# Will this change to a Trainium2 kernel pass its check?

The kernel runs 4 model parts in a row (deberta, vae, musicgen, opt350) on the 8 cores of one Trainium2 chip. It is written with Tile and Bass and kept as a source tree under src/, which a build step joins into one file. The check builds it, runs it in the instruction-level simulator with the race detector on, and compares the outputs with a reference. The source before the change passes.

## The change

~~~diff
--- a/src/common/softmax.py
+++ b/src/common/softmax.py
@@ -3,23 +3,25 @@
 LOWEST = -3.0e38
 def soften(k, s, scores, p, small, scale, ready, masked=None):
     nc, dve, act = k.nc, s.dve, s.act
-    top, neg, total, inv = (small[:, i, :] for i in range(4))
-    source = []
+    col = lambda i, h: small[:, i, h:h + 1]
+    exps = []
     for h, ps in enumerate(scores):
         dve.after(s.pe, ready[h])
         if masked:
             mask, work = masked
-            dve.up(nc.vector.tensor_tensor_reduce(work[:, h, :], ps, mask, 1.0, LOWEST, ALU.add, ALU.max, top[:, h:h + 1]))
-            source.append(work[:, h, :])
+            source = work[:, h, :]
+            dve.up(nc.vector.tensor_tensor_reduce(source, ps, mask, 1.0, LOWEST, ALU.add, ALU.max, col(0, h)))
         else:
-            dve.up(nc.vector.tensor_reduce(top[:, h:h + 1], ps, mybir.AxisListType.X, ALU.max))
-            source.append(ps)
-    dve.after(dve)
-    act.after(dve, dve.up(nc.vector.tensor_scalar(neg, top, -scale, None, ALU.mult)))
-    for h, ps in enumerate(source):
-        n = act.up(nc.scalar.activation(p[:, h, :], ps, ACT.Exp, bias=neg[:, h:h + 1], scale=scale, accum_out=total[:, h:h + 1]))
-    dve.after(act, n)
-    dve.up(nc.vector.reciprocal(inv, total))
-    dve.after(dve)
-    return [dve.up(nc.vector.tensor_scalar(p[:, h, :], p[:, h, :], inv[:, h:h + 1], None, ALU.mult)) for h in range(len(scores))]
+            source = ps
+            dve.up(nc.vector.tensor_reduce(col(0, h), ps, mybir.AxisListType.X, ALU.max))
+        dve.after(dve)
+        act.after(dve, dve.up(nc.vector.tensor_scalar(col(1, h), col(0, h), -scale, None, ALU.mult)))
+        exps.append(act.up(nc.scalar.activation(p[:, h, :], source, ACT.Exp, bias=col(1, h), scale=scale, accum_out=col(2, h))))
+    steps = []
+    for h, n in enumerate(exps):
+        dve.after(act, n)
+        dve.up(nc.vector.reciprocal(col(3, h), col(2, h)))
+        dve.after(dve)
+        steps.append(dve.up(nc.vector.tensor_scalar(p[:, h, :], p[:, h, :], col(3, h), None, ALU.mult)))
+    return steps
 
~~~

## Review

The change splits soften in src/common/softmax.py into per-head steps with separate waits on DVE and ACT. This look asks which files use soften, and where the helpers up and after are defined in src.

~~~text
$ grep -rnE 'soften|def (up|after)|softmax' src
src/musicgen/attention.py:3:from src.common.softmax import soften
src/musicgen/attention.py:30:    finished = soften(k, s, scores, m.p, m.soft, SCALE, at, (k.consts.causal32, m.s) if masked else None)
src/schedule.py:44:def after_norm(k, m, e):
src/common/section.py:5:    def up(self, inst, by=1):
src/common/section.py:9:    def after(self, other, n=None):
src/common/softmax.py:4:def soften(k, s, scores, p, small, scale, ready, masked=None):
~~~

The grep gave one caller, src/musicgen/attention.py line 30, and the definitions of up and after in src/common/section.py lines 5 and 9. This look asks how up increments and how after waits, and which engine and semaphore each section holds.

~~~text
$ cat -n src/common/section.py | sed -n '1,60p'
1	ENGINES = ("tensor", "scalar", "vector", "gpsimd", "sync")
2	class Steps:
3	    def __init__(self, engine, sem, done):
4	        self.engine, self.sem, self.done, self.n = engine, sem, done, 0
5	    def up(self, inst, by=1):
6	        inst.then_inc(self.sem, by)
7	        self.n += by
8	        return self.n
9	    def after(self, other, n=None):
10	        if n != 0:
11	            self.engine.wait_ge(other.sem, other.n if n is None else n)
12	    def last(self, *tensors):
13	        assert self.n, "nothing counted yet"
14	        self.done.setdefault((self.sem, self.n), []).extend(t if hasattr(t, "space") and hasattr(t, "ap") and not hasattr(t, "alloc_name") else t[:] for t in tensors)
15	class Sections:
16	    def __init__(self, tc, nc, sets=2):
17	        self.tc, self.nc, self.turn = tc, nc, 0
18	        self.sets = [{e: tc.alloc_semaphore(f"step_{e}_{i}") for e in ENGINES[:4]} for i in range(sets)]
19	        self.dma = {}
20	    def open(self, name, dma=()):
21	        sems = self.sets[self.turn % len(self.sets)]
22	        self.turn += 1
23	        for d in dma:
24	            if d not in self.dma:
25	                self.dma[d] = self.tc.alloc_semaphore(f"dma_{d}")
26	        return Section(self, name, sems, {d: self.dma[d] for d in dma})
27	class Section:
28	    def __init__(self, owner, name, sems, dma):
29	        self.done = {}
30	        self.guard = owner.tc.tile_critical(name=name, done=self.done)
31	        nc = owner.nc
32	        self.pe, self.act, self.dve, self.pool = (Steps(getattr(nc, e), sems[e], self.done) for e in ENGINES[:4])
33	        self.dma = {d: Steps(nc.sync, sem, self.done) for d, sem in dma.items()}
34	    def __enter__(self):
35	        self.guard.__enter__()
36	        return self
37	    def __exit__(self, *error):
38	        return self.guard.__exit__(*error)
~~~

This look asks how src/musicgen/attention.py builds scores and at, passes m.p and m.soft, and uses the counts returned in finished.

~~~text
$ cat -n src/musicgen/attention.py | sed -n '1,70p'
1	from concourse import mybir
2	from src.common import rows
3	from src.common.softmax import soften
4	from src.common.warm import keep_warm
5	from src.musicgen.config import KB, SCALE, T
6	ALU, ACT = mybir.AluOpType, mybir.ActivationFunctionType
7	def project(k, s, m, ready, jobs):
8	    nc = k.nc
9	    for a in range(KB):
10	        s.pe.after(*ready[a])
11	        for bank, w, out, rowwise in jobs:
12	            lhsT, rhs = (m.hT[:, a, :], m.w[w][:, a, :]) if rowwise else (m.w[w][:, a, :], m.hT[:, a, :])
13	            mm = nc.tensor.matmul(k.arena.bank(bank)[:, 0:T], lhsT, rhs, start=a == 0, stop=a == KB - 1)
14	            if a == KB - 1:
15	                s.pe.up(mm)
16	    for i, (bank, w, out, rowwise) in enumerate(jobs):
17	        e = s.dve if i % 2 == 0 else s.act
18	        e.after(s.pe, s.pe.n - len(jobs) + 1 + i)
19	        copy = nc.vector.tensor_copy if i % 2 == 0 else nc.scalar.copy
20	        yield e, e.up(copy(out[:], k.arena.bank(bank)[:, 0:T]))
21	def attend(k, s, m, kT, v, mix, masked, kept):
22	    nc, bank = k.nc, k.arena.bank
23	    pe, dve = s.pe, s.dve
24	    heads = [slice(64 * h, 64 * h + 64) for h in range(2)]
25	    for step in kept[:2]:
26	        pe.after(*step)
27	    scores = [bank(4 + h)[:, 0:T] for h in range(2)]
28	    at = [pe.up(nc.tensor.matmul(scores[h], m.qT[rows_, :], kT[rows_, :], start=True, stop=True)) for h, rows_ in enumerate(heads)]
29	    keep_warm(k, 7, 6)
30	    finished = soften(k, s, scores, m.p, m.soft, SCALE, at, (k.consts.causal32, m.s) if masked else None)
31	    ps = k.arena.bank_bf(6)[:, 0:2 * T].rearrange("p (h t) -> p h t", h=2)
32	    for step in kept[2:]:
33	        pe.after(*step)
34	    for h in range(2):
35	        pe.after(dve, finished[h])
36	        mm = nc.tensor.transpose(ps[:, h, :], m.p[:, h, :], k.consts.eye[:])
37	    dve.after(pe, pe.up(mm))
38	    pe.after(dve, dve.up(nc.vector.tensor_copy(m.pT[:], ps)))
39	    for h, rows_ in enumerate(heads):
40	        mm = nc.tensor.matmul(bank(7)[rows_, 0:T], v[:, rows_], m.pT[:, h, :], start=True, stop=True)
41	    dve.after(pe, pe.up(mm))
42	    dve.up(nc.vector.tensor_copy(mix[:], bank(7)[:, 0:T]))
43	def project_out(k, s, m, got, w, warm=8):
44	    nc, steps = k.nc, []
45	    for n in range(2):
46	        cols = slice(512 * n, 512 * n + 512)
47	        for r in range(8):
48	            mm = nc.tensor.matmul(k.arena.bank(n), got[:, r, :], m.w[w][:, r, cols], start=r == 0, stop=r == 7)
49	        s.dve.after(s.pe, s.pe.up(mm))
50	        steps.append((s.dve, s.dve.up(nc.vector.tensor_tensor(m.x[:, cols], m.x[:, cols], k.arena.bank(n), ALU.add))))
51	    keep_warm(k, 7, warm)
52	    return steps
53	def normed(k, s, m, which, ready, then=None):
54	    cut = 128 * rows.SPLIT
55	    parts = [(m.x[:, c], m.xn[:, c]) for c in (slice(0, cut), slice(cut, 1024))]
56	    sources = [(m.x[:, 512 * i:512 * i + 512], step) for i, step in enumerate(ready)]
57	    return turned(k, s, m, which, rows.normalize(k, s, sources, parts, m.small, then))
58	def turned(k, s, m, which, parts, same=False):
59	    return rows.turn(k, s, m.xn, m.hT, k.mp.span("g_" + which, KB), k.mp.span("b_" + which, KB), parts, (0, 1), same)
60	def finish(k, s, m, pe, dve, act):
61	    s.pe.last(m.xn, m.hT, k.consts.eye, k.arena.psum, *pe)
62	    s.dve.last(m.x, m.xn, m.hT, m.small, k.mp.cols, k.arena.psum, *dve)
63	    s.act.last(m.x, m.xn, m.hT, m.small, k.mp.cols, k.consts.eps, k.arena.psum, *act)
64	def to_itself(k, m, source):
65	    nc = k.nc
66	    with k.sections.open("m_self") as s:
67	        parts = rows.normalize(k, s, [(source[:], None)], [(source[:], m.xn[:, 0:512])], m.small)
68	        ready = turned(k, s, m, "a", parts, same=True)
69	        kept = list(project(k, s, m, ready, ((2, "q", m.qT, False), (3, "k", m.kT, False), (6, "v", m.v, True))))
70	        for half in range(2):
~~~

In section.py lines 5 to 11, up adds to the engine's own semaphore and after waits for a count; attention.py line 30 passes m.p, m.soft, m.s. Head 0's exponential may now run while head 1's maximum is written, so sharing between those tiles counts. This look asks where they are placed.

~~~text
$ grep -rnE 'soft\b|"(p|s|pT|soft|small)"|m\.(s|p|pT)\b|causal32|\b(p|s|pT)=' src
src/deberta/layer.py:26:    near = out[0:256, :].rearrange("(p r t) c -> p t r c", p=2, r=8)
src/deberta/layer.py:27:    far = out[256:1280, :].rearrange("(a p b t) c -> p b t a c", a=4, p=2, b=2)
src/deberta/load.py:25:    up = k.ins["deberta_w_up"][:, :].rearrange("(a p) c -> p a c", p=128)
src/musicgen/layer.py:19:        x.scatter(3, m.got_rows[:], m.part[:], "R (S p) c -> S (R p) c", p=16)
src/musicgen/plan.py:33:        self.soft = at("m_soft", [128, 4, 2], F32, o + 7_520)
src/musicgen/attention.py:30:    finished = soften(k, s, scores, m.p, m.soft, SCALE, at, (k.consts.causal32, m.s) if masked else None)
src/musicgen/attention.py:36:        mm = nc.tensor.transpose(ps[:, h, :], m.p[:, h, :], k.consts.eye[:])
src/musicgen/attention.py:38:    pe.after(dve, dve.up(nc.vector.tensor_copy(m.pT[:], ps)))
src/musicgen/attention.py:40:        mm = nc.tensor.matmul(bank(7)[rows_, 0:T], v[:, rows_], m.pT[:, h, :], start=True, stop=True)
src/musicgen/attention.py:74:        s.pe.last(m.xn, m.hT, k.consts.eye, k.arena.psum, m.w["q"], m.w["k"], m.w["v"], m.qT, m.kT, m.v, m.p, m.pT)
src/musicgen/attention.py:75:        s.dve.last(source, m.xn, m.hT, m.small, k.mp.cols, k.arena.psum, m.qT, m.v, m.s, m.p, m.pT, m.soft, m.mix[0], k.consts.all32)
src/musicgen/attention.py:76:        s.act.last(m.hT, m.small, k.mp.cols, k.consts.eps, k.arena.psum, m.kT, m.s, m.p, m.soft)
src/musicgen/attention.py:83:        finish(k, s, m, (m.w["o"], m.w["cq"], m.got[0], m.qT, m.ckT, m.cv, m.p, m.pT),
src/musicgen/attention.py:84:               (m.qT, m.p, m.pT, m.soft, m.mix[1]), (m.p, m.soft))
src/vae/layer.py:9:            k.stream.load(w, (w[:], k.ins["vae_w_" + n][:, :, :].rearrange("j (a p) c -> p j a c", p=128)))
src/common/stream.py:14:        self.load(tensor, (tensor[:], source.rearrange("(a p) c -> p a c", p=128)))
~~~

The grep placed m_soft as [128, 4, 2] F32 at offset o + 7_520 in src/musicgen/plan.py line 33, and gave no placement for m.p or m.s. This look asks for the offsets and sizes of all tiles in that plan, so overlap of p with s can be worked out.

~~~text
$ cat -n src/musicgen/plan.py | sed -n '1,43p'
1	from src.common.arena import BF, F32
2	from src.common.map import MUSICGEN_DOWN, MUSICGEN_WEIGHTS, MUSICGEN_WORK
3	from src.musicgen.config import DIM, HB, HID, KB, MB, MEM, T, TAIL
4	class Plan:
5	    def __init__(self, arena):
6	        at, o = arena.place, MUSICGEN_WEIGHTS
7	        self.w = {n: at(f"m_w_{n}", [128, KB, 128], BF, o + 2_048 * i) for i, n in enumerate(("q", "k", "v", "cq"))}
8	        o += 8_192
9	        self.w |= {n: at(f"m_w_{n}", [128, MB, 128], BF, o + 1_536 * i) for i, n in enumerate(("ck", "cv"))}
10	        o += 3_072
11	        self.w |= {n: at(f"m_w_{n}", [128, KB, DIM], BF, o + 16_384 * i) for i, n in enumerate(("o", "co"))}
12	        o += 32_768
13	        self.w["up"] = at("m_w_up", [128, KB, HID], BF, o)
14	        self.mem = at("m_mem", [128, MEM], BF, o + 8_192)
15	        self.memT = at("m_memT", [128, MB, T], BF, o + 9_728)
16	        self.ckT = at("m_ckT", [128, T], BF, o + 11_264)
17	        self.cv = at("m_cv", [128, 128], BF, o + 11_520)
18	        self.w["down"] = at("m_w_down", [128, HB, DIM], BF, MUSICGEN_DOWN)
19	        o = MUSICGEN_WORK
20	        self.x = at("m_x", [T, DIM], F32, o)
21	        self.xn = at("m_xn", [T, DIM], BF, o + 4_096)
22	        self.hT = at("m_hT", [128, KB, T], BF, o + 6_144)
23	        o += 8_192
24	        self.qT = at("m_qT", [128, T], BF, o)
25	        self.kT = at("m_kT", [128, T], BF, o + 256)
26	        self.v = at("m_v", [128, 128], BF, o + 512)
27	        self.s = at("m_s", [T, 2, T], F32, o + 768)
28	        self.p = at("m_p", [T, 2, T], BF, o + 1_792)
29	        self.pT = at("m_pT", [T, 2, T], BF, o + 2_304)
30	        self.mix = [at(f"m_mix{i}", [128, T], BF, o + 2_816 + 256 * i) for i in range(2)]
31	        self.got = [at(f"m_got{i}", [128, 8, T], BF, o + 3_328 + 2_048 * i) for i in range(2)]
32	        self.small = at("m_small", [128, 24], F32, o + 7_424)
33	        self.soft = at("m_soft", [128, 4, 2], F32, o + 7_520)
34	        o += 7_552
35	        self.hid = at("m_hid", [128, HB, T], BF, o)
36	        self.part = at("m_part", [T, DIM], BF, o + 1_024)
37	        self.tail = at("m_tail", [128, KB, TAIL], BF, o + 3_072)
38	        self.got_tail = at("m_got_tail", [128, 8, KB * TAIL], BF, o + 3_456)
39	        self.xT_tail = at("m_xT_tail", [128, KB, TAIL], F32, o + 6_528)
40	        o += 7_296
41	        self.got_rows = at("m_got_rows", [128, DIM], BF, o)
42	        self.y2_mine = at("m_y2_mine", [16, DIM], BF, MUSICGEN_WORK + 6_144)
43	        self.y2 = at("m_y2", [128, DIM], BF, MUSICGEN_WORK + 4_096)
~~~

The plan imports from src/common/arena.py, and attention.py takes its score banks from k.arena.bank, banks 4 and 5 in line 27. This look asks how bank numbers map to bytes of PSUM, and so whether the two heads' scores lie apart.

~~~text
$ cat -n src/common/arena.py | sed -n '1,21p'
1	from concourse import mybir
2	BF, F32 = mybir.dt.bfloat16, mybir.dt.float32
3	SIZE = 212_800
4	BANK = 512
5	class Arena:
6	    def __init__(self, tc, stack):
7	        self.nc = tc.nc
8	        self.base = -(-self.nc.sbuf_base // 64) * 64
9	        slack = self.base - self.nc.sbuf_base
10	        stack.enter_context(self.nc.sbuf_tensor("arena", [128, SIZE + slack], mybir.dt.uint8))
11	        self.psum = stack.enter_context(self.nc.psum_tensor("psum", [128, 8 * BANK], F32))
12	    def place(self, name, shape, dtype, offset):
13	        width = mybir.dt.size(dtype) if hasattr(mybir.dt, "size") else {BF: 2, F32: 4}[dtype]
14	        for n in shape[1:]:
15	            width *= n
16	        assert offset % 32 == 0 and 0 <= offset and offset + width <= SIZE, (name, offset, width)
17	        return self.nc.alloc_sbuf_tensor_at(name, shape, dtype, offset=self.base + offset)
18	    def bank(self, i, n=1):
19	        return self.psum[:, i * BANK:(i + n) * BANK]
20	    def bank_bf(self, i, n=1):
21	        return self.bank(i, n).bitcast(BF)
~~~

In the plan, m_s starts at o + 768, m_p at o + 1_792, and m_soft is [128, 4, 2] F32, so the two heads' statistics are neighbouring 4-byte columns that ACT and DVE may now touch at once. This look asks where the race detector lives and what granule it compares.

~~~text
$ grep -rnE '[Rr]ace.?[Dd]etect|race_detect|granul' lib/concourse
(library or docs, not printed)
~~~

The plan lines leave T unread, while m_p begins 1_024 bytes after m_s and each row of m_s holds 2 T values. This look asks for T and for SCALE, to decide whether head 1 of m_s reaches into m_p.

~~~text
$ grep -rnE . src/musicgen/config.py
1:T, DIM, MEM = 128, 1024, 768
2:KB, MB = DIM // 128, MEM // 128
3:HID = 512
4:HB = HID // 128
5:SCALE = 0.125
6:TAIL = 24
7:VECTORS = ("g_a", "b_a", "g_c", "b_c", "g_m", "b_m")
8:CORES = ("core_a", "core_b", "hbm")
9:SPEC = {f"musicgen_w_{n}": (None, CORES) for n in ("q", "k", "v", "cq", "ck", "cv", "up")} | {"musicgen_w_down": (CORES, None)}
~~~

The grep of lib pointed to race_detector.pyi lines 2 to 241, and config.py gives T = 128, so m_s fills 2 times 128 times 4, that is 1_024 bytes, and ends where m_p begins. This look asks what granule race_detector.pyi lines 1 to 72 describe.

~~~text
$ cat -n lib/concourse/race_detector.pyi | sed -n '1,72p'
(library or docs, not printed)
~~~

race_detector.pyi imports AccessFootprint from memory_access_tracker. This look asks whether that module compares exact bytes or rounded blocks.

~~~text
$ grep -rnE 'class |def |byte|align|round|overlap|stride' lib/concourse/memory_access_tracker.pyi
(library or docs, not printed)
~~~

The stub describes an access to SBUF or PSUM by its partitions and its bytes, each with strides; no rounding shown. attention.py calls normalize and turn from rows.py ahead of attend. This look asks what rows.py leaves on ACT and DVE, and whether it waits on intermediate counts.

~~~text
$ cat -n src/common/rows.py | sed -n '1,46p'
1	from concourse import mybir
2	ALU, ACT = mybir.AluOpType, mybir.ActivationFunctionType
3	SPLIT = 5
4	def normalize(k, s, sources, parts, small, then=None):
5	    nc, dve, act = k.nc, s.dve, s.act
6	    for i, (ap, step) in enumerate(sources):
7	        if step:
8	            dve.after(*step)
9	        dve.up(nc.vector.bn_stats(small[:, 6 * i:6 * i + 6], ap))
10	    mean, var, r, shift = (small[:, i:i + 1] for i in (12, 13, 14, 15))
11	    dve.after(dve)
12	    dve.up(nc.vector.bn_aggr(small[:, 12:14], small[:, 0:6 * len(sources)]))
13	    act.after(dve)
14	    act.up(nc.scalar.activation(r, var, ACT.Ln, bias=k.consts.eps[0:var.shape[0], :]))
15	    act.after(act)
16	    dve.after(act, act.up(nc.scalar.activation(r, r, ACT.Exp, scale=-0.5)))
17	    if then:
18	        then()
19	    centred = lambda x, xn: dve.up(nc.vector.tensor_scalar(xn, x, mean, r, ALU.subtract, ALU.mult))
20	    if len(parts) == 1:
21	        return [(dve, centred(*parts[0]))] * 2
22	    if then:
23	        return [(dve, centred(*part)) for part in parts]
24	    act.after(dve, dve.up(nc.vector.scalar_tensor_tensor(shift, mean, -1.0, r, ALU.mult, ALU.mult)))
25	    x, xn = parts[1]
26	    return [(dve, centred(*parts[0])), (act, act.up(nc.scalar.activation(xn, x, ACT.Identity, bias=shift, scale=r)))]
27	def turn(k, s, xn, hT, gain, bias, ready, banks, same=False):
28	    nc, t, steps = k.nc, xn.shape[0], {}
29	    ranges = (range(SPLIT), range(SPLIT, 8))
30	    views = [k.arena.bank_bf(b)[:, 0:len(r) * t].rearrange("p (a t) -> p a t", t=t) for b, r in zip(banks, ranges)]
31	    for part, blocks in enumerate(ranges):
32	        s.pe.after(*ready[part])
33	        for a in blocks:
34	            c = 128 * (a % 4 if same else a)
35	            mm = nc.tensor.transpose(views[part][:, a - blocks[0], :], xn[:, c:c + 128], k.consts.eye[0:t, 0:t])
36	        s.pe.up(mm)
37	    for part, (e, blocks) in enumerate(zip((s.dve, s.act), ranges)):
38	        e.after(s.pe, s.pe.n - 1 + part)
39	        for a in blocks:
40	            ps, g, b = views[part][:, a - blocks[0], :], gain[:, a:a + 1], bias[:, a:a + 1]
41	            if part:
42	                e.up(nc.scalar.activation(hT[:, a, :], ps, ACT.Identity, bias=b, scale=g))
43	            else:
44	                e.up(nc.vector.tensor_scalar(hT[:, a, :], ps, g, b, ALU.mult, ALU.add))
45	            steps[a] = e, e.n
46	    return [steps[a] for a in range(8)]
~~~

rows.py lines 38 to 46 give ACT counts one by one that project waits on.

## Verdict

1. Maximum, exponential and scaling were already issued per head; the change also splits the negation, the reciprocal and DVE's wait on ACT by head, and puts each head's negation and exponential right after its maximum, so ACT may exponentiate head 0 while DVE works on head 1.
2. SBUF: m_soft is [128, 4, 2] F32 (plan.py 33), and each head uses its own 4-byte columns. The stub describes such an access by partitions and bytes with strides. m_s spans o + 768 to o + 1_792, 2 times 128 times 4 bytes, where m_p starts; heads are disjoint. Closed.
3. PSUM: heads use banks 4 and 5 (attention.py 27); unmasked ACT on 4 and DVE on 5 differ. The transpose writes bank 6 after finished[0] and kept[2:] (lines 32 to 36); it may now run beside exp 1 on bank 5 or m_s. Closed.
4. Read after write: dve.after(dve) precedes each negation and scaling; ACT waits for its negation; DVE waits for each exponential before its reciprocal. Closed, except that whether accum_out's write precedes the increment was not read; the old code relied on it for the last head. Likely safe.
5. Counts: up counts each engine's increments in program order; rows.py 45 already records intermediate counts, and attention.py 10 waits on them. ACT still adds 2, and last() takes final counts (section.py 12 to 14). Closed by these lines, the detector's own rule unread.
6. Order: DVE issues both negations before waiting for ACT, so no cycle.
7. The greatest risk, step 4's accumulator, likely holds: passes.

Forecast: passes.

## The check

~~~text
tile_stack_deberta_vae_musicgen_opt350.py: 41 modules, 1907 lines
Relative error of output 0 in the simulator: 2.821e-03
Relative error of output 1 in the simulator: 3.688e-03
Relative error of output 2 in the simulator: 4.618e-03
Relative error of output 3 in the simulator: 8.952e-03
1 passed
~~~

## What the pass rests on

The run passed with four outputs within 8.952e-03, so the verdict holds, and accum_out's place relative to the increment is borne out without being shown. This look asks for the exact lines of the changed softmax.py, to take away only the per-head wait of DVE on ACT.

~~~text
$ cat -n src/common/softmax.py | sed -n '1,27p'
1	from concourse import mybir
2	ALU, ACT = mybir.AluOpType, mybir.ActivationFunctionType
3	LOWEST = -3.0e38
4	def soften(k, s, scores, p, small, scale, ready, masked=None):
5	    nc, dve, act = k.nc, s.dve, s.act
6	    col = lambda i, h: small[:, i, h:h + 1]
7	    exps = []
8	    for h, ps in enumerate(scores):
9	        dve.after(s.pe, ready[h])
10	        if masked:
11	            mask, work = masked
12	            source = work[:, h, :]
13	            dve.up(nc.vector.tensor_tensor_reduce(source, ps, mask, 1.0, LOWEST, ALU.add, ALU.max, col(0, h)))
14	        else:
15	            source = ps
16	            dve.up(nc.vector.tensor_reduce(col(0, h), ps, mybir.AxisListType.X, ALU.max))
17	        dve.after(dve)
18	        act.after(dve, dve.up(nc.vector.tensor_scalar(col(1, h), col(0, h), -scale, None, ALU.mult)))
19	        exps.append(act.up(nc.scalar.activation(p[:, h, :], source, ACT.Exp, bias=col(1, h), scale=scale, accum_out=col(2, h))))
20	    steps = []
21	    for h, n in enumerate(exps):
22	        dve.after(act, n)
23	        dve.up(nc.vector.reciprocal(col(3, h), col(2, h)))
24	        dve.after(dve)
25	        steps.append(dve.up(nc.vector.tensor_scalar(p[:, h, :], p[:, h, :], col(3, h), None, ALU.mult)))
26	    return steps
~~~

The lines show that softmax.py line 22 waits on each head's own exponential count before lines 23 and 25 read col(2, h) and p[:, h, :]. This trial asks what the check reports when head 1 waits on head 0's count alone.

With exps[0] in place of n, head 0 stays guarded, but nothing orders the exponential of head 1, which writes col(2, 1) and p[:, 1, :], before the reciprocal and scaling of head 1. The kernel should fail with a data race between ACT and DVE in m_soft or m_p, in section m_self, the first that calls attend.

~~~diff
--- a/src/common/softmax.py
+++ b/src/common/softmax.py
@@ -19,7 +19,7 @@
         exps.append(act.up(nc.scalar.activation(p[:, h, :], source, ACT.Exp, bias=col(1, h), scale=scale, accum_out=col(2, h))))
     steps = []
     for h, n in enumerate(exps):
-        dve.after(act, n)
+        dve.after(act, exps[0])
         dve.up(nc.vector.reciprocal(col(3, h), col(2, h)))
         dve.after(dve)
         steps.append(dve.up(nc.vector.tensor_scalar(p[:, h, :], p[:, h, :], col(3, h), None, ALU.mult)))
~~~

The race detector likely raises a RaceCondition between the activation of line 19 and the reciprocal of line 23, on m_soft, for head 1; a report of unwritten bytes is the less likely outcome.

~~~text
tile_stack_deberta_vae_musicgen_opt350.py: 41 modules, 1907 lines
E   concourse.bass_interp.WorkerRaceCondition: Worker process crashed during simulation: 1 (exit code 1), 2 (exit code 1), 3 (exit code 1), 4 (exit code 1), 5 (exit code 1), 6 (exit code 1), 7 (exit code 1), 8 (exit code 1)
E   Worker 1 raised bass_rust.RaceCondition: Single-core race (core 0)
E   READ(timed_kernel/m_soft_242) without proper synchronization with prior op WRITE(timed_kernel/m_soft_242) which is Activation instruction #132, but this READ is only synchronized with Activation instructions through #131.
E   Prior Instruction I-3084 : ACT Activation wait:S[step_vector_1]>=111 out=[dt.bfloat16@timed_kernel/m_p_235_set+128:[[256, 128], [1, 128]], dt.float32@timed_kernel/m_soft_242_set+5:[[8, 128], [1, 1]]] in=[dt.float32@timed_kernel/m_s_234_set+128:[[256, 128], [1, 128]], dt.float32@timed_kernel/m_soft_242_set+3:[[8, 128], [1, 1]], 0.125, 0] func=ActivationFunctionType.Exp  update:S[step_scalar_1]++1 layer=timed_kernel
E   Current Instruction I-3090 : DVE Reciprocal wait:S[step_scalar_1]>=56 out=[dt.float32@timed_kernel/m_soft_242_set+7:[[8, 128], [1, 1]]] in=[dt.float32@timed_kernel/m_soft_242_set+5:[[8, 128], [1, 1]]]  update:S[step_vector_1]++1 layer=timed_kernel
E   Prior WRITE AP: PhysicalAccessPattern(ap=[[8, 128], [1, 1]], offset=5, dtype=dt.float32, dynamic_ap_info=None, memref='timed_kernel/m_soft_242', memsetref='timed_kernel/m_soft_242_set', shape_register=None, bass_ap=None)
E   Current READ AP: PhysicalAccessPattern(ap=[[8, 128], [1, 1]], offset=5, dtype=dt.float32, dynamic_ap_info=None, memref='timed_kernel/m_soft_242', memsetref='timed_kernel/m_soft_242_set', shape_register=None, bass_ap=None)
E   Shadow view of prior WRITE:1790
E   Shadow view of current READ:1790
E   Prior Instruction Traceback:
E     File "test_sim_stack_deberta_vae_musicgen_opt350.py", line 1161, in test_tile_stack_deberta_vae_musicgen_opt350
E       _rtest()
E     File "test_sim_stack_deberta_vae_musicgen_opt350.py", line 867, in test_tile_stack_deberta_vae_musicgen_opt350
E       _ret = tile_stack_deberta_vae_musicgen_opt350_kernel(tc, ins, outs)
E     File "src/main.py:8, in tile_stack_deberta_vae_musicgen_opt350_kernel
E       schedule__run(tc, ins, outs)
E     File "src/schedule.py:101, in schedule__run
E       musicgen_layer__run(k, m, e.rows, o.xT, [vae_attention__home(e), deberta_layer__home(d)])
E     File "src/musicgen/layer.py:11, in musicgen_layer__run
E       musicgen_attention__to_itself(k, m, source)
E     File "src/musicgen/attention.py:73, in musicgen_attention__to_itself
E       musicgen_attention__attend(k, s, m, m.kT, m.v, m.mix[0], True, kept)
E     File "src/musicgen/attention.py:30, in musicgen_attention__attend
E       finished = common_softmax__soften(k, s, scores, m.p, m.soft, musicgen_config__SCALE, at, (k.consts.causal32, m.s) if masked else None)
E     File "src/common/softmax.py:19, in common_softmax__soften
E       exps.append(act.up(nc.scalar.activation(p[:, h, :], source, common_softmax__ACT.Exp, bias=col(1, h), scale=scale, accum_out=col(2, h))))
E   Current Instruction Traceback:
E     File "test_sim_stack_deberta_vae_musicgen_opt350.py", line 1161, in test_tile_stack_deberta_vae_musicgen_opt350
E       _rtest()
E     File "test_sim_stack_deberta_vae_musicgen_opt350.py", line 867, in test_tile_stack_deberta_vae_musicgen_opt350
E       _ret = tile_stack_deberta_vae_musicgen_opt350_kernel(tc, ins, outs)
E     File "src/main.py:8, in tile_stack_deberta_vae_musicgen_opt350_kernel
E       schedule__run(tc, ins, outs)
E     File "src/schedule.py:101, in schedule__run
E       musicgen_layer__run(k, m, e.rows, o.xT, [vae_attention__home(e), deberta_layer__home(d)])
E     File "src/musicgen/layer.py:11, in musicgen_layer__run
E       musicgen_attention__to_itself(k, m, source)
E     File "src/musicgen/attention.py:73, in musicgen_attention__to_itself
E       musicgen_attention__attend(k, s, m, m.kT, m.v, m.mix[0], True, kept)
E     File "src/musicgen/attention.py:30, in musicgen_attention__attend
...
E     File "src/common/softmax.py:23, in common_softmax__soften
E       dve.up(nc.vector.reciprocal(col(3, h), col(2, h)))
E   caused by RuntimeError: in instruction I-3090: OpDebugInfo(OpDebugInfoData { op_name: None, tensorizer_id: None, filename: Some("tile_stack_deberta_vae_musicgen_opt350.py"), lineno: Some(1011), bass_funcname: Some("common_softmax__soften"), kernel_name: Some("test_tile_stack_deberta_vae_musicgen_opt350:timed_kernel"), 
E   (The other workers' errors are in this exception's `raised`, and on stderr.)
1 failed
~~~

## Why

In src/common/softmax.py, each head uses its own columns of m_soft and its own half of m_p. Line 22 makes DVE wait for the ACT count that line 19 returned for that head, before line 23 reads col(2, h) and line 25 rescales p[:, h, :]. The changed kernel passed. With exps[0] in place of n, the detector raised RaceCondition: the Reciprocal, waiting for step_scalar_1 >= 56, was synchronized with Activation instructions through #131, while #132 wrote the m_soft column that it read. That run isolates head 1's wait; the waits at lines 17, 18 and 24 and the separation of banks were not tried.

In both versions that passed, DVE read a head's total after waiting for an ACT count that included that head's exponential; with head 1 waiting on head 0's count, the check failed.

Read before the verdict: src/common/section.py:1-60, src/musicgen/attention.py:1-70, src/musicgen/plan.py:1-43, src/common/arena.py:1-21, lib/concourse/race_detector.pyi:1-72, src/common/rows.py:1-46.
